# Will this change to a Trainium2 kernel pass its check?

The kernel runs 3 model parts in a row (cnx2, whispe, mpt1b) on the 8 cores of one Trainium2 chip. It is written with Tile and Bass and kept as a source tree under src/, which a build step joins into one file. The check builds it, runs it in the instruction-level simulator with the race detector on, and compares the outputs with a reference. The source before the change passes.

## The change

~~~diff
--- a/src/cnx2/plan.py
+++ b/src/cnx2/plan.py
@@ -3,7 +3,7 @@
 from concourse.expressions_rust import smax, smin
 from src.cnx2.config import C, F, G, HALO, HID, OWN, ROWS, T, TAPS
 from src.common import columns, rows
-from src.common.state import BF, F32, P, spread
+from src.common.state import BF, F32, P, spread, whole
 TAP_VECTORS = ("cnx2_taps0",)
 VECTORS = ("cnx2_g_a0", "cnx2_b_a0", "cnx2_b_up0", "cnx2_grn0")
 def plan(p):
@@ -36,21 +36,24 @@
     p.add("c_yt", [P, C], BF, "attn", "oproj")
 def front_loads(k):
     first = smin(smax(k.pid * OWN - HALO, 0), T - ROWS)
-    k.stream.load(k.t("c_x")[:], k.ins["cnx2_x"][bass.ds(first, ROWS), :])
     shift = np.array([[3.0]] + [[0.0]] * 6 + [[-3.0]], np.float32)
     table = k.nc.inline_tensor(shift, name="cnx2_shift")
-    k.stream.load(k.t("c_shift")[:], spread(table[bass.ds(k.pid, 1), :], [P, 1]))
+    return [
+        whole(k, "c_x", k.ins["cnx2_x"][bass.ds(first, ROWS), :]),
+        whole(k, "c_shift", spread(table[bass.ds(k.pid, 1), :], [P, 1])),
+    ]
 def up_loads(k):
-    k.stream.load(k.t("c_wup")[:], k.ins["cnx2_w_up0"][:, :].rearrange("(g p) f -> p g f", p=P))
+    return [whole(k, "c_wup", k.ins["cnx2_w_up0"][:, :].rearrange("(g p) f -> p g f", p=P))]
 def scale_loads(k):
-    k.stream.load(k.t("c_ls")[:], spread(k.ins["cnx2_ls0"][:].unsqueeze(0), [P, C]))
-    k.stream.load(k.t("c_lrow")[:], k.ins["cnx2_b_down0"][:].unsqueeze(0))
+    return [
+        whole(k, "c_ls", spread(k.ins["cnx2_ls0"][:].unsqueeze(0), [P, C])),
+        whole(k, "c_lrow", k.ins["cnx2_b_down0"][:].unsqueeze(0)),
+    ]
 def down_loads(k):
-    k.stream.load(k.t("c_wdn")[:], k.ins["cnx2_w_down0"][:, :].rearrange("(f p) c -> p f c", p=P))
+    return [whole(k, "c_wdn", k.ins["cnx2_w_down0"][:, :].rearrange("(f p) c -> p f c", p=P))]
 def residual_loads(k):
-    x = k.ins["cnx2_x"]
-    for at, i in enumerate((4, 5, 4, 5, 0, 1, 2, 3)):
-        k.stream.load(k.t("c_xr")[16 * at : 16 * at + 16, :], x[bass.ds(k.pid * 16 + 128 * i, 16), :])
+    x, r = k.ins["cnx2_x"], k.t("c_xr")
+    return [[(r, r[16 * at : 16 * at + 16, :], x[bass.ds(k.pid * 16 + 128 * i, 16), :]) for at, i in enumerate((4, 5, 4, 5, 0, 1, 2, 3))]]
 def views(k, names):
     v = [k.ins[n] for n in names]
     return [x[:].rearrange("(n p) -> n p", p=P) if len(x.shape) == 1 else x[:, :].rearrange("j (g p) -> (j g) p", p=P) for x in v]
--- a/src/cnx2/up.py
+++ b/src/cnx2/up.py
@@ -9,8 +9,7 @@
         tiles = [(2 * wave + a, n, k.bank(4 * wave + 2 * a + n, [P, N], F32, "up")) for a in range(2) for n in range(2)]
         for chunk in range(2):
             if wave == 0 and chunk == 1:
-                k.stream.after(last)
-                window()
+                window(last)
             for f, n, ps in tiles:
                 for i in range(4):
                     g = 4 * chunk + i
--- a/src/common/columns.py
+++ b/src/common/columns.py
@@ -3,11 +3,15 @@
     p.add(f"{name}_rows", [rows, P], BF, "start", "norm0")
     p.add(f"{name}_b", [P, rows], BF, "start", last)
     p.add(f"{name}_f", [P, rows], F32, "start", last)
+def copies(k, name, vectors):
+    rows, at, out = k.t(f"{name}_rows"), 0, []
+    for v in vectors:
+        out.append((rows, rows[at : at + v.shape[0], :], v))
+        at += v.shape[0]
+    return out
 def load(k, name, vectors, engine):
-    rows, at = k.t(f"{name}_rows"), 0
-    for v in vectors:
-        engine.dma_start(rows[at : at + v.shape[0], :], v)
-        at += v.shape[0]
+    for _, out, src in copies(k, name, vectors):
+        engine.dma_start(out, src)
 def turn(k, name, vectors, bank):
     rows = k.t(f"{name}_rows")
     total = sum(v.shape[0] for v in vectors)
--- a/src/common/consts.py
+++ b/src/common/consts.py
@@ -1,6 +1,6 @@
 import numpy as np
 from concourse import bass, mybir
-from src.common.state import BF, F32, P
+from src.common.state import BF, F32, P, whole
 EQ = mybir.AluOpType.is_equal
 def plan(p):
     p.add("ident", [P, P], BF, "start", "end")
@@ -43,12 +43,14 @@
         for j in range(8):
             b[r, 8 * r + j, j] = 1
     return q.reshape(P, 4, 64), h.reshape(P, 2, 8), b
-def load(k):
+def loads(k):
     q, h, b = pick_tables()
     both = np.concatenate([q.reshape(P, 256), h.reshape(P, 16)], axis=1)
-    k.stream.load(k.t("pick_f")[:], k.nc.inline_tensor(both, name="pick_table")[:, :])
     table = k.nc.inline_tensor(b, name="pick_b_table")
-    k.stream.load(k.t("pick_b")[:], table[bass.ds(k.pid, 1), :, :].rearrange("o b j -> (o b) j"))
+    return [
+        whole(k, "pick_f", k.nc.inline_tensor(both, name="pick_table")[:, :]),
+        whole(k, "pick_b", table[bass.ds(k.pid, 1), :, :].rearrange("o b j -> (o b) j")),
+    ]
 def cast(k):
     k.dve.tensor_copy(k.t("pick_q")[:].rearrange("p i n -> p (i n)"), k.t("pick_f")[:, :256])
     k.dve.tensor_copy(k.t("pick_h")[:].rearrange("p h j -> p (h j)"), k.t("pick_f")[:, 256:])
--- a/src/common/filler.py
+++ /dev/null
@@ -1,11 +0,0 @@
-class Filler:
-    def __init__(self):
-        self.steps = []
-    def add(self, *steps):
-        self.steps += steps
-    def take(self, n=1):
-        for _ in range(min(n, len(self.steps))):
-            self.steps.pop(0)()
-    def rest(self):
-        self.take(len(self.steps))
-
--- a/src/common/state.py
+++ b/src/common/state.py
@@ -15,6 +15,9 @@
         return self.arena.get(name)
     def bank(self, first, shape, dtype=F32, name="ps"):
         return self.arena.bank(first, shape, dtype, name)
+def whole(k, name, src):
+    t = k.t(name)
+    return [(t, t[:], src)]
 def spread(ap, shape):
     return ap.broadcast_to(list(shape))
 
--- a/src/common/stream.py
+++ b/src/common/stream.py
@@ -1,14 +1,21 @@
 from concourse import mybir
 SYNC = mybir.DependencyInfo(mybir.DependencyClass.Sync, mybir.DependencyReason.DATA)
+RING = 32
+PER_COPY = 16
 class Stream:
     def __init__(self, k):
-        self.k, self.gate = k, None
-    def after(self, instruction):
-        self.gate = instruction
-    def load(self, tile, src):
-        d = self.k.sp.dma_start(tile, src)
-        if self.gate is not None:
-            self.k.tc.add_manual_dep(d.ins, self.gate.ins.name, SYNC, reason="window of the stream")
-            self.gate = None
-        return d
+        self.k, self.turn = k, 0
+        self.ring = [k.tc.alloc_semaphore(f"stream_{i}") for i in range(RING)]
+    def window(self, name, entries, after=None):
+        done = {}
+        with self.k.tc.tile_critical(name=f"stream_{name}", done=done) as section:
+            if after is not None:
+                self.k.tc.add_manual_dep(section, after.ins.name, SYNC, reason="window of the stream")
+            for copies in entries:
+                sem = self.ring[self.turn % RING]
+                self.turn += 1
+                for _, out, src in copies:
+                    self.k.sp.dma_start(out, src).then_inc(sem, PER_COPY)
+                tiles = list({id(t): t for t, _, _ in copies}.values())
+                done[(sem, PER_COPY * len(copies))] = tiles
 
--- a/src/mpt1b/plan.py
+++ b/src/mpt1b/plan.py
@@ -1,18 +1,18 @@
 from src.common import columns
-from src.common.state import BF, F32, P
+from src.common.state import BF, F32, P, whole
 from src.mpt1b.config import B, CHUNKS, COLS, E, G, HPC, PAIRS, PAST, RUN
 VECTORS = ("mpt1b_g_a",)
 ROWS = 2 * G
 def plan(p):
-    p.add("m_wraw", [P, 2 * G, 3, COLS], BF, "attn", "norm3")
-    p.add("m_w", [P, G, 3, COLS], BF, "oproj", "qkv3")
-    p.add("m_wtmp", [P, 3, COLS], F32, "oproj", "norm3")
-    p.add("m_wo", [P, 2 * G, COLS], BF, "ffn", "oproj3")
+    p.add("m_wraw", [P, 2 * G, 3, COLS], BF, "down", "qkv")
+    p.add("m_w", [P, G, 3, COLS], BF, "turn", "qkv3")
+    p.add("m_wtmp", [P, 3, COLS], F32, "turn", "qkv")
+    p.add("m_wo", [P, 2 * G, COLS], BF, "oproj", "oproj3")
     turned = (("start", "norm0", "norm0"), ("start", "norm0", "norm0"), ("up", "grn", "grn"), ("up", "norm1", "turn"))
     for i, (loaded, begin, end) in enumerate(turned):
         p.add(f"m_k{i}", [P, CHUNKS // 4, RUN, E], BF, loaded, end)
         p.add(f"m_kT{i}", [E, PAIRS // 4, PAST], BF, begin, "scores")
-        p.add(f"m_v{i}", [P, PAIRS // 4, E], BF, "ffn", "mix")
+        p.add(f"m_v{i}", [P, PAIRS // 4, E], BF, "attn", "mix")
     p.add("m_slope", [PAIRS, 1], BF, "start", "norm0")
     p.add("m_nslope", [PAIRS, 1], F32, "start", "norm0")
     p.add("m_alibi", [PAIRS, PAST + 1], F32, "start", "scores")
@@ -32,17 +32,15 @@
     p.add("m_own", [B, COLS], BF, "oproj3", "end")
 def key_loads(k, quarters):
     past = k.ins["mpt1b_k_past"][:, :, :, :].flatten().rearrange("(q c p j e) -> q p c j e", q=4, p=P, j=RUN, e=E)
-    for i in quarters:
-        k.stream.load(k.t(f"m_k{i}")[:], past[i])
+    return [whole(k, f"m_k{i}", past[i]) for i in quarters]
 def weight_loads(k):
-    w = k.ins
-    for i, n in enumerate("qkv"):
-        k.stream.load(k.t("m_wraw")[:, :, i, :], w[f"mpt1b_w_{n}"][:, :].rearrange("(g p) f -> p g f", p=P))
-def value_loads(k):
-    for i in range(4):
-        k.stream.load(k.t(f"m_v{i}")[:], k.ins["mpt1b_v_past"][i * B // 4 : (i + 1) * B // 4, :, :, :].rearrange("b h s e -> s (b h) e"))
+    w = k.t("m_wraw")
+    return [[(w, w[:, :, i, :], k.ins[f"mpt1b_w_{n}"][:, :].rearrange("(g p) f -> p g f", p=P)) for i, n in enumerate("qkv")]]
+def value_loads(k, quarters):
+    past = k.ins["mpt1b_v_past"]
+    return [whole(k, f"m_v{i}", past[i * B // 4 : (i + 1) * B // 4, :, :, :].rearrange("b h s e -> s (b h) e")) for i in quarters]
 def project_loads(k):
-    k.stream.load(k.t("m_wo")[:], k.ins["mpt1b_w_o"][:, :].rearrange("(g p) f -> p g f", p=P))
+    return [whole(k, "m_wo", k.ins["mpt1b_w_o"][:, :].rearrange("(g p) f -> p g f", p=P))]
 def views(k):
     return [k.ins[v][:].rearrange("(n p) -> n p", p=P) for v in VECTORS]
 
--- a/src/schedule.py
+++ b/src/schedule.py
@@ -3,7 +3,6 @@
 from src.cnx2 import plan as cplan
 from src.common import columns, consts, deliver, exchange, gains, rows
 from src.common.arena import Arena, Plan
-from src.common.filler import Filler
 from src.common.state import Ctx
 from src.mpt1b import kcache, mix, scores
 from src.mpt1b import oproj as moproj
@@ -50,18 +49,14 @@
     taps_v, cv, wv = cplan.views(k, cplan.TAP_VECTORS), cplan.views(k, cplan.VECTORS), wplan.views(k) + mplan.views(k)
     columns.load(k, "ct", taps_v, k.act)
     k.pid = k.sp.partition_id()
-    cplan.front_loads(k)
+    k.stream.window("front", cplan.front_loads(k) + cplan.up_loads(k) + mplan.key_loads(k, (0, 1)))
     consts.make(k)
     conv.offsets(k)
     consts.warm(k, 8, 6)
     columns.load(k, "cv", cv, k.act)
     kcache.slopes(k, k.act)
-    cplan.up_loads(k)
-    columns.load(k, "wm", wv, k.sp)
-    mplan.key_loads(k, (0, 1))
-    consts.load(k)
-    cplan.residual_loads(k)
-    cplan.scale_loads(k)
+    small = consts.loads(k) + cplan.residual_loads(k) + cplan.scale_loads(k) + [columns.copies(k, "wm", wv)]
+    k.stream.window("small", small)
     (taps,), (taps_b,) = columns.turn(k, "ct", taps_v, 7)
     diagonals = conv.diagonals(k, taps, taps_b)
     next(diagonals)
@@ -86,10 +81,9 @@
 def first_layer(k, x, c_grn, keys):
     alternate(keys[:16])
     consts.warm(k, 4, 6)
-    def window():
-        cplan.down_loads(k)
-        mplan.key_loads(k, (2, 3))
-        wplan.attention_loads(k)
+    def window(after):
+        loads = cplan.down_loads(k) + mplan.key_loads(k, (2, 3)) + wplan.attention_loads(k)
+        k.stream.window("up", loads, after)
     up.up(k, pieces(k.t("rx_a"), 2, 96), window, lambda: finish.bias_rows(k))
     consts.table(k, EXP)
     y0 = finish.begin(k, slice(64, 128), (6, 7))
@@ -104,8 +98,7 @@
         for i in range(4):
             first = down.down(k, part, half, i, i, i)
             if half == i == 0:
-                k.stream.after(first)
-                wplan.project_loads(k)
+                k.stream.window("down", mplan.weight_loads(k), first)
         x.scatter_rows(recv[:, half, :, :].rearrange("p i c -> p (i c)"), part[:, half, :, :].rearrange("p i c -> p (i c)"))
     return y0
 def second_layer(k, x, y0, vectors, keys):
@@ -128,14 +121,24 @@
     gather_groups(k, x, h1T, k.t("w_h1"))
     for half, ps in enumerate(y0):
         k.act.copy(k.t("c_y0")[OWN, 512 * half : 512 * half + 512], ps)
-    alternate(keys[25:])
+    joins = mqkv.joins(k, m_g)
+    for i, step in enumerate(keys[25:]):
+        step("act")
+        if i < 5:
+            joins[i]()
+    x.scatter_rows(recvt.rearrange("p h i c -> p (h i c)"), partt[:].rearrange("p h i c -> p (h i c)"))
     x.gather_rows(k.t("rx_y0")[:], k.t("c_y0")[64:80, :])
-    x.scatter_rows(recvt.rearrange("p h i c -> p (h i c)"), partt[:].rearrange("p h i c -> p (h i c)"))
     consts.warm(k, 8, 5)
-    qkv.qkv(k, h1T)
-    wplan.forward_loads(k)
-    mplan.weight_loads(k)
+    last = qkv.project(k, h1T)
+    for step in joins[5:]:
+        step()
+    k.stream.window("attn", wplan.project_loads(k) + wplan.forward_loads(k) + mplan.value_loads(k, (0, 1)), last)
+    qkv.finish(k)
     qkv.turn_v(k, 5)
+    yt = finish.begin(k, slice(0, 32), (2, 3))
+    for half in range(2):
+        finish.sums(k, yt, half, recvt[:, half, :, :])
+        k.act.copy(k.t("c_yt")[64:96, 512 * half : 512 * half + 512], yt[half])
     attn.attend(k)
     x.scatter(k.t("rx_mix")[:], k.t("w_mix")[:].rearrange("p s a t -> p s (a t)"))
     k.pool.tensor_copy(k.t("c_y0")[LOW, :], k.t("rx_y0")[LOW, :])
@@ -144,25 +147,17 @@
     x2 = oproj.begin(k, (0, 1))
     for step in gains.scale(k, k.t("w_wup"), g_m):
         step()
-    yt = finish.begin(k, slice(0, 32), (2, 3))
-    for half in range(2):
-        finish.sums(k, yt, half, recvt[:, half, :, :])
-        k.act.copy(k.t("c_yt")[64:96, 512 * half : 512 * half + 512], yt[half])
-    oproj.project(k, x2, k.t("rx_mix"))
-    fill = Filler()
-    fill.add(*mqkv.joins(k, m_g))
-    fill.take(2)
+    deliver.rows(k, x, "tx_0", k.t("c_y0"), 4, k.outs[0][:512, :])
+    deliver.rows(k, x, "tx_1", k.t("c_yt"), 2, k.outs[0][512:, :])
+    last = oproj.project(k, x2, k.t("rx_mix"))
+    k.stream.window("oproj", mplan.value_loads(k, (2, 3)) + mplan.project_loads(k), last)
     n = rows.normalize(k, "w_n2", x2, slice(0, 128), 1e-5)
     rows.turn(k, n, slice(0, 128), (4, 5), [(k.t("w_h2c"), LOW), (k.t("w_h2o"), OWN)])
-    gather_groups(k, x, pieces(k.t("rx_b"), 2, 64), k.t("w_h2o"))
     ffn.up_crit(k, (2, 3))
     oproj.keep(k, x2)
-    fill.take(1)
     ffn.down_crit(k, 6)
     x.scatter_tokens(k.t("rx_crit")[:], k.t("w_partc")[:])
-    deliver.rows(k, x, "tx_0", k.t("c_y0"), 4, k.outs[0][:512, :])
-    deliver.rows(k, x, "tx_1", k.t("c_yt"), 2, k.outs[0][512:, :])
-    fill.take(1)
+    gather_groups(k, x, pieces(k.t("rx_b"), 2, 64), k.t("w_h2o"))
     y1c = wfinish.begin(k, (0, 1), 0, 8, k.t("pick_b")[:])
     wfinish.crit_sums(k, y1c, k.t("rx_crit")[:])
     n = rows.normalize(k, "w_n3", y1c, slice(0, 8), 1e-5)
@@ -172,16 +167,11 @@
     k.dve.tensor_copy(k.t("w_y1c")[:, 512:1024], y1c[1])
     rows.turn(k, k.t("w_y1c")[:], slice(0, 8), (6, 7), [(n3T[:, 1, :, :], slice(0, 8))])
     x.gather(k.t("rx_n3")[:].rearrange("p r a t -> p r (a t)"), n3T[:].rearrange("p a g j -> p (a g j)"))
-    fill.rest()
 def last_part(k, x):
     h2T, part = pieces(k.t("rx_b"), 2, 64), k.t("w_part")
     recv = k.t("rx_c")[:].rearrange("p (h i c) -> p h i c", h=2, i=4)
     for f in range(4):
-        last = ffn.up(k, f, h2T, 2 + f % 2)
-        if f == 0:
-            k.stream.after(last)
-            mplan.value_loads(k)
-            mplan.project_loads(k)
+        ffn.up(k, f, h2T, 2 + f % 2)
     consts.table(k, EXP)
     n3 = k.t("rx_n3")
     mqkv.qkv(k, n3, 6)
--- a/src/whispe/attn.py
+++ b/src/whispe/attn.py
@@ -14,37 +14,37 @@
     m = k.t("w_m")
     k.dve.tensor_reduce(m[:, 0, i : i + 1], ps[:], AX, MAX, negate=True)
     k.act.activation(k.t("w_p")[:, t, h, :], ps[:], EXP, bias=m[:, 0, i : i + 1], accum_out=m[:, 1, i : i + 1])
-def divide(k, i):
-    t, h = STEPS[i]
-    p, m = k.t("w_p")[:, t, h, :], k.t("w_m")
-    k.dve.reciprocal(m[:, 2, i : i + 1], m[:, 1, i : i + 1])
-    k.dve.tensor_scalar(p, p, m[:, 2, i : i + 1], None, MUL)
 def turn(k, i):
     t, h = STEPS[i]
     ps = k.bank(5 + i % 2, [P, R, P], BF, "turn")
     for r in range(R):
         k.pe.transpose(ps[:, r, :], k.t("w_p")[:, t, h, r * P : (r + 1) * P], k.t("ident")[:])
     (k.dve.tensor_copy if i % 4 == 3 else k.act.copy)(k.t("w_pT")[:, t, h, :, :], ps[:])
-def mix(k, t):
-    v, pT, out = k.t("w_v"), k.t("w_pT"), k.t("w_mix")
-    ps = k.bank(7, [P, P], F32, "mix")
-    for h in range(HPC):
-        at = slice(h * E, h * E + E)
-        for r in range(R):
-            k.pe.matmul(ps[at, :], v[:, r, at], pT[:, t, h, r, :], start=r == 0, stop=r == R - 1)
-    k.dve.tensor_copy(out[:, :, 1, 16 * t : 16 * t + 16], ps[:].rearrange("p (s q) -> p s q", q=16))
+def mix(k, i, ps):
+    t, h = STEPS[i]
+    at, m = slice(h * E, h * E + E), k.t("w_m")
+    for r in range(R):
+        k.pe.matmul(ps[:, at], k.t("w_pT")[:, t, h, r, :], k.t("w_v")[:, r, at], start=r == 0, stop=r == R - 1)
+    k.dve.reciprocal(m[:, 2, i : i + 1], m[:, 1, i : i + 1])
+    k.dve.tensor_scalar(k.t("w_rows")[:, t, at], ps[:, at], m[:, 2, i : i + 1], None, MUL)
+def place(k, t):
+    out = k.t("w_mix")
+    ps = k.bank(3, [P, P], BF, "mixT")
+    k.pe.transpose(ps[:], k.t("w_rows")[:, t, :], k.t("ident")[:])
+    k.act.copy(out[:, :, 1, 16 * t : 16 * t + 16], ps[:].rearrange("p (s q) -> p s q", q=16))
     if t == 0:
-        k.dve.tensor_copy(k.t("w_mixc")[:], ps[:, 0:64])
-        k.pool.tensor_copy(out[:, :, 0, :], spread(k.t("w_mixc")[:].unsqueeze(1), [P, 8, 64]))
+        k.act.copy(out[:, :, 0, :], spread(ps[:, 0:64].unsqueeze(1), [P, 8, 64]))
 def attend(k):
     n = len(STEPS)
-    for i in range(n + 2):
+    for i in range(n + 5):
         if i < n:
             exponent(k, i, scores(k, i))
-        if 1 <= i <= n:
-            divide(k, i - 1)
-        if i >= 2:
+        if 2 <= i < n + 2:
             turn(k, i - 2)
-            if i % 2:
-                mix(k, (i - 2) // 2)
+        if 3 <= i < n + 3:
+            if (i - 3) % HPC == 0:
+                rows = k.bank((7, 2)[(i - 3) // HPC % 2], [P, P], F32, "mix")
+            mix(k, i - 3, rows)
+        if i >= 5 and (i - 5) % HPC == HPC - 1:
+            place(k, (i - 5) // HPC)
 
--- a/src/whispe/oproj.py
+++ b/src/whispe/oproj.py
@@ -12,7 +12,8 @@
     w = k.t("w_wo")
     for h, ps in enumerate(halves):
         for r in range(8):
-            k.pe.matmul(ps, mix[:, r, :], w[:, r, 512 * h : 512 * h + 512], start=False, stop=r == 7)
+            last = k.pe.matmul(ps, mix[:, r, :], w[:, r, 512 * h : 512 * h + 512], start=False, stop=r == 7)
+    return last
 def keep(k, halves):
     for h, ps in enumerate(halves):
         k.act.copy(k.t("w_x2")[:, 512 * h : 512 * h + 512], ps)
--- a/src/whispe/plan.py
+++ b/src/whispe/plan.py
@@ -1,17 +1,17 @@
 from src.common import columns, rows
-from src.common.state import BF, F32, P
+from src.common.state import BF, F32, P, whole
 from src.whispe.config import C, F, G, HID, HPC, OWN, R, T
 VECTORS = ("whispe_g_a", "whispe_b_a", "whispe_g_m", "whispe_b_m", "whispe_b_q", "whispe_b_k", "whispe_b_v", "whispe_b_up")
 ROWS = 4 * G + 3 + F
 def plan(p):
     p.add("w_wqkv", [P, G, 3, P], BF, "up", "qkv")
-    p.add("w_wo", [P, 8, C], BF, "down", "oproj")
+    p.add("w_wo", [P, 8, C], BF, "qkv", "oproj")
     p.add("w_wup", [P, G, HID], BF, "qkv", "ffn")
     p.add("w_wdn", [P, F, C], BF, "qkv", "mix")
     p.add("w_bqkv", [P, 3], F32, "start", "qkv")
     p.add("w_bup", [P, F], F32, "start", "ffn")
-    p.add("w_bo", [1, C], BF, "down", "oproj")
-    p.add("w_bd", [1, C], BF, "down", "end")
+    p.add("w_bo", [1, C], BF, "qkv", "oproj")
+    p.add("w_bd", [1, C], BF, "qkv", "end")
     rows.plan(p, "w_n1", "norm1", "norm1")
     p.add("w_h1", [P, G, OWN], BF, "norm1", "qkv")
     for n in "qkv":
@@ -20,8 +20,8 @@
     p.add("w_m", [P, 3, HPC * R], F32, "attn", "attn")
     p.add("w_p", [P, R, HPC, T], BF, "attn", "attn")
     p.add("w_pT", [P, R, HPC, R, P], BF, "attn", "attn")
+    p.add("w_rows", [P, R, P], BF, "attn", "attn")
     p.add("w_mix", [P, 8, 2, OWN], BF, "attn", "oproj")
-    p.add("w_mixc", [P, OWN], BF, "attn", "attn")
     p.add("w_x2", [P, C], F32, "oproj", "end")
     rows.plan(p, "w_n2", "norm2", "norm2")
     p.add("w_h2c", [P, G, OWN], BF, "norm2", "crit")
@@ -35,17 +35,19 @@
     p.add("w_part", [P, 2, 4, 512], BF, "scores", "end")
     p.add("w_y1", [P, C], BF, "end", "end")
 def attention_loads(k):
-    w = k.ins
-    for i, n in enumerate("qkv"):
-        k.stream.load(k.t("w_wqkv")[:, :, i, :], w[f"whispe_w_{n}"][:, :].rearrange("(g p) f -> p g f", p=P))
+    w = k.t("w_wqkv")
+    return [[(w, w[:, :, i, :], k.ins[f"whispe_w_{n}"][:, :].rearrange("(g p) f -> p g f", p=P)) for i, n in enumerate("qkv")]]
 def project_loads(k):
-    k.stream.load(k.t("w_wo")[:], k.ins["whispe_w_o"][:, :].rearrange("(r p) c -> p r c", p=P))
-    for t, n in (("w_bo", "whispe_b_o"), ("w_bd", "whispe_b_down")):
-        k.stream.load(k.t(t)[:], k.ins[n][:].unsqueeze(0))
+    return [
+        whole(k, "w_wo", k.ins["whispe_w_o"][:, :].rearrange("(r p) c -> p r c", p=P)),
+        whole(k, "w_bo", k.ins["whispe_b_o"][:].unsqueeze(0)),
+        whole(k, "w_bd", k.ins["whispe_b_down"][:].unsqueeze(0)),
+    ]
 def forward_loads(k):
-    w = k.ins
-    k.stream.load(k.t("w_wup")[:], w["whispe_w_up"][:, :].rearrange("(g p) f -> p g f", p=P))
-    k.stream.load(k.t("w_wdn")[:], w["whispe_w_down"][:, :].rearrange("(f p) c -> p f c", p=P))
+    return [
+        whole(k, "w_wup", k.ins["whispe_w_up"][:, :].rearrange("(g p) f -> p g f", p=P)),
+        whole(k, "w_wdn", k.ins["whispe_w_down"][:, :].rearrange("(f p) c -> p f c", p=P)),
+    ]
 def views(k):
     return [k.ins[v][:].rearrange("(n p) -> n p", p=P) for v in VECTORS]
 
--- a/src/whispe/qkv.py
+++ b/src/whispe/qkv.py
@@ -7,8 +7,8 @@
         for g in range(G):
             k.pe.matmul(ps[:, i : i + 1], w[:, g, i, :], narrow[:, g : g + 1], start=g == 0, stop=g == G - 1)
     k.dve.tensor_tensor(k.t("w_bqkv")[:], ps[:], own, ADD)
-def qkv(k, h1T):
-    ps = {n: k.bank(bank, [P, T], F32, n) for _, n, bank, _ in ORDER}
+def project(k, h1T):
+    ps = k.held = {n: k.bank(bank, [P, T], F32, n) for _, n, bank, _ in ORDER}
     for chunk in range(2):
         for at, n, _, _ in ORDER:
             for i in range(4):
@@ -16,9 +16,11 @@
                 rhs = h1T[:, chunk, :, i, :].rearrange("p r (i q) -> p i r q", q=16)
                 last = k.pe.matmul(ps[n][:], k.t("w_wqkv")[:, g, at, :], rhs, start=g == 0, stop=g == G - 1)
             if chunk == 1 and n == "k":
-                k.stream.after(last)
+                mark = last
+    return mark
+def finish(k):
     for at, n, _, scale in ORDER:
-        k.dve.tensor_scalar(k.t(f"w_{n}T")[:], ps[n][:], k.t("w_bqkv")[:, at : at + 1], scale, ADD, MUL)
+        k.dve.tensor_scalar(k.t(f"w_{n}T")[:], k.held[n][:], k.t("w_bqkv")[:, at : at + 1], scale, ADD, MUL)
 def turn_v(k, bank):
     ps = k.bank(bank, [P, R, P], BF, "v")
     for r in range(R):
~~~

## Review

The diff replaces per-load stream transfers by critical sections with a ring of 32 semaphores. This look asks how src/schedule.py orders phases, banks and loads before the change.

~~~text
$ cat -n src/schedule.py | sed -n '1,80p'
1	from concourse import mybir
2	from src.cnx2 import conv, down, finish, grn, up
3	from src.cnx2 import plan as cplan
4	from src.common import columns, consts, deliver, exchange, gains, rows
5	from src.common.arena import Arena, Plan
6	from src.common.filler import Filler
7	from src.common.state import Ctx
8	from src.mpt1b import kcache, mix, scores
9	from src.mpt1b import oproj as moproj
10	from src.mpt1b import plan as mplan
11	from src.mpt1b import qkv as mqkv
12	from src.whispe import attn, ffn, oproj, qkv
13	from src.whispe import finish as wfinish
14	from src.whispe import plan as wplan
15	STAGES = (
16	    "start conv norm0 up grn down tail norm1 turn qkv attn oproj norm2 crit norm3 ffn qkv3 scores softmax mix oproj3 end"
17	).split()
18	OWN, LOW = slice(64, 128), slice(0, 64)
19	EXP, GELU = mybir.ActivationFunctionType.Exp, mybir.ActivationFunctionType.Gelu_apprx_tanh
20	def plan_all():
21	    p = Plan(STAGES)
22	    consts.plan(p)
23	    exchange.plan(p)
24	    deliver.plan(p)
25	    cplan.plan(p)
26	    wplan.plan(p)
27	    mplan.plan(p)
28	    columns.plan(p, "wm", wplan.ROWS + mplan.ROWS, "crit")
29	    return p
30	def run(tc, ins, outs):
31	    plan = plan_all()
32	    print("SBUF bytes a partition:", plan.place())
33	    with tc.sbuf_pool(name="arena", bufs=1) as sbuf, tc.psum_pool(name="banks", bufs=1) as psum:
34	        k = Ctx(tc, ins, outs, Arena(plan, sbuf, psum))
35	        with exchange.Exchange(k) as x, tc.manual_schedule():
36	            c_grn, vectors = front(k, x)
37	            keys = kcache.turns(k, (4, 5))
38	            y0 = first_layer(k, x, c_grn, keys)
39	            second_layer(k, x, y0, vectors, keys)
40	            last_part(k, x)
41	def pieces(t, c, n):
42	    return t[:, : c * 32 * n].rearrange("p (c r g t) -> p c r g t", c=c, r=8, g=4)
43	def gather_groups(k, x, out, own):
44	    for c in range(2):
45	        x.gather(out[:, c, :, :, :].rearrange("p r g t -> p r (g t)"), own[:, 4 * c : 4 * c + 4, :].rearrange("p g t -> p (g t)"))
46	def alternate(steps):
47	    for i, step in enumerate(steps):
48	        step("dve" if i % 2 else "act")
49	def front(k, x):
50	    taps_v, cv, wv = cplan.views(k, cplan.TAP_VECTORS), cplan.views(k, cplan.VECTORS), wplan.views(k) + mplan.views(k)
51	    columns.load(k, "ct", taps_v, k.act)
52	    k.pid = k.sp.partition_id()
53	    cplan.front_loads(k)
54	    consts.make(k)
55	    conv.offsets(k)
56	    consts.warm(k, 8, 6)
57	    columns.load(k, "cv", cv, k.act)
58	    kcache.slopes(k, k.act)
59	    cplan.up_loads(k)
60	    columns.load(k, "wm", wv, k.sp)
61	    mplan.key_loads(k, (0, 1))
62	    consts.load(k)
63	    cplan.residual_loads(k)
64	    cplan.scale_loads(k)
65	    (taps,), (taps_b,) = columns.turn(k, "ct", taps_v, 7)
66	    diagonals = conv.diagonals(k, taps, taps_b)
67	    next(diagonals)
68	    conv.selection(k)
69	    conv.turn(k)
70	    next(diagonals, None)
71	    consts.make_rest(k)
72	    halves = conv.convolve(k)
73	    n = rows.normalize(k, "c_n", halves, slice(0, 96), 1e-6)
74	    rows.turn(k, n, slice(0, 96), (4, 5), [(k.t("c_h"), slice(0, 96))])
75	    gather_groups(k, x, pieces(k.t("rx_a"), 2, 96), k.t("c_h"))
76	    (c_ga, _, c_bup, c_grn), (_, c_ba, _, _) = columns.turn(k, "cv", cv, 7)
77	    gains.bias(k, k.t("c_bup")[:], k.t("c_wup"), c_ba, c_bup, 6)
78	    for step in gains.scale(k, k.t("c_wup"), c_ga):
79	        step()
80	    vectors = columns.turn(k, "wm", wv, 7)
~~~

The first lines of src/schedule.py showed the order of the front phase up to line 80. This look asks how src/common/arena.py places tiles, shares bytes between them and hands out banks.

~~~text
$ cat -n src/common/arena.py | sed -n '1,80p'
1	from concourse import mybir
2	SBUF_BYTES = 207 * 1024
3	BANK = 2048
4	SIZE = {mybir.dt.bfloat16: 2, mybir.dt.float32: 4}
5	class Spec:
6	    def __init__(self, name, shape, dtype, first, last):
7	        self.name, self.shape, self.dtype, self.first, self.last = name, list(shape), dtype, first, last
8	        n = SIZE[dtype]
9	        for d in shape[1:]:
10	            n *= d
11	        self.bytes = -(-n // 32) * 32
12	        self.offset = None
13	    def meets(self, other):
14	        return self.first <= other.last and other.first <= self.last
15	class Plan:
16	    def __init__(self, stages):
17	        self.order = {s: i for i, s in enumerate(stages)}
18	        self.specs = {}
19	    def add(self, name, shape, dtype, first, last):
20	        assert name not in self.specs, name
21	        self.specs[name] = Spec(name, shape, dtype, self.order[first], self.order[last])
22	    def _first_fit(self, order):
23	        done = []
24	        for s in order:
25	            at = 0
26	            for o in sorted((o for o in done if o.meets(s)), key=lambda o: o.offset):
27	                if at + s.bytes <= o.offset:
28	                    break
29	                at = max(at, o.offset + o.bytes)
30	            s.offset = at
31	            done.append(s)
32	        return max(s.offset + s.bytes for s in done)
33	    def place(self):
34	        specs = list(self.specs.values())
35	        keys = (
36	            lambda s: (-(s.last - s.first) * s.bytes, s.name),
37	            lambda s: (-s.bytes, s.first - s.last, s.name),
38	            lambda s: (s.first - s.last, -s.bytes, s.name),
39	            lambda s: (-(s.bytes // 4096), s.first - s.last, s.name),
40	            lambda s: (s.first, -s.last, -s.bytes, s.name),
41	            lambda s: (-s.last, s.first, -s.bytes, s.name),
42	        )
43	        best = min(range(len(keys)), key=lambda i: self._first_fit(sorted(specs, key=keys[i])))
44	        top = self._first_fit(sorted(specs, key=keys[best]))
45	        assert top <= SBUF_BYTES, f"the plan needs {top} bytes of each partition"
46	        return top
47	class Arena:
48	    def __init__(self, plan, sbuf, psum):
49	        self.plan, self.sbuf, self.psum, self.made = plan, sbuf, psum, {}
50	    def get(self, name):
51	        if name not in self.made:
52	            s = self.plan.specs[name]
53	            self.made[name] = self.sbuf.tile(s.shape, s.dtype, name=name, offset=s.offset)
54	        return self.made[name]
55	    def bank(self, first, shape, dtype=mybir.dt.float32, name="ps"):
56	        return self.psum.tile(list(shape), dtype, name=f"{name}_b{first}", offset=first * BANK)
~~~

This look asks how src/whispe/attn.py assigns its banks and steps, since the change adds banks 2 and 3 to those of the attention.

~~~text
$ cat -n src/whispe/attn.py | sed -n '1,50p'
1	from concourse import mybir
2	from src.common.state import AX, BF, F32, MAX, MUL, P, spread
3	from src.whispe.config import E, HPC, R, T
4	EXP = mybir.ActivationFunctionType.Exp
5	STEPS = [(t, h) for t in range(R) for h in range(HPC)]
6	def scores(k, i):
7	    t, h = STEPS[i]
8	    at = slice(h * E, h * E + E)
9	    ps = k.bank((0, 1, 4)[i % 3], [P, T], F32, "scores")
10	    k.pe.matmul(ps[:], k.t("w_qT")[at, t * P : (t + 1) * P], k.t("w_kT")[at, :], start=True, stop=True)
11	    return ps
12	def exponent(k, i, ps):
13	    t, h = STEPS[i]
14	    m = k.t("w_m")
15	    k.dve.tensor_reduce(m[:, 0, i : i + 1], ps[:], AX, MAX, negate=True)
16	    k.act.activation(k.t("w_p")[:, t, h, :], ps[:], EXP, bias=m[:, 0, i : i + 1], accum_out=m[:, 1, i : i + 1])
17	def divide(k, i):
18	    t, h = STEPS[i]
19	    p, m = k.t("w_p")[:, t, h, :], k.t("w_m")
20	    k.dve.reciprocal(m[:, 2, i : i + 1], m[:, 1, i : i + 1])
21	    k.dve.tensor_scalar(p, p, m[:, 2, i : i + 1], None, MUL)
22	def turn(k, i):
23	    t, h = STEPS[i]
24	    ps = k.bank(5 + i % 2, [P, R, P], BF, "turn")
25	    for r in range(R):
26	        k.pe.transpose(ps[:, r, :], k.t("w_p")[:, t, h, r * P : (r + 1) * P], k.t("ident")[:])
27	    (k.dve.tensor_copy if i % 4 == 3 else k.act.copy)(k.t("w_pT")[:, t, h, :, :], ps[:])
28	def mix(k, t):
29	    v, pT, out = k.t("w_v"), k.t("w_pT"), k.t("w_mix")
30	    ps = k.bank(7, [P, P], F32, "mix")
31	    for h in range(HPC):
32	        at = slice(h * E, h * E + E)
33	        for r in range(R):
34	            k.pe.matmul(ps[at, :], v[:, r, at], pT[:, t, h, r, :], start=r == 0, stop=r == R - 1)
35	    k.dve.tensor_copy(out[:, :, 1, 16 * t : 16 * t + 16], ps[:].rearrange("p (s q) -> p s q", q=16))
36	    if t == 0:
37	        k.dve.tensor_copy(k.t("w_mixc")[:], ps[:, 0:64])
38	        k.pool.tensor_copy(out[:, :, 0, :], spread(k.t("w_mixc")[:].unsqueeze(1), [P, 8, 64]))
39	def attend(k):
40	    n = len(STEPS)
41	    for i in range(n + 2):
42	        if i < n:
43	            exponent(k, i, scores(k, i))
44	        if 1 <= i <= n:
45	            divide(k, i - 1)
46	        if i >= 2:
47	            turn(k, i - 2)
48	            if i % 2:
49	                mix(k, (i - 2) // 2)
~~~

This look asks which stage each tile of src/mpt1b/plan.py spans, with m_wraw, m_w, m_wtmp, m_wo and m_v moved by the change.

~~~text
$ cat -n src/mpt1b/plan.py | sed -n '1,50p'
1	from src.common import columns
2	from src.common.state import BF, F32, P
3	from src.mpt1b.config import B, CHUNKS, COLS, E, G, HPC, PAIRS, PAST, RUN
4	VECTORS = ("mpt1b_g_a",)
5	ROWS = 2 * G
6	def plan(p):
7	    p.add("m_wraw", [P, 2 * G, 3, COLS], BF, "attn", "norm3")
8	    p.add("m_w", [P, G, 3, COLS], BF, "oproj", "qkv3")
9	    p.add("m_wtmp", [P, 3, COLS], F32, "oproj", "norm3")
10	    p.add("m_wo", [P, 2 * G, COLS], BF, "ffn", "oproj3")
11	    turned = (("start", "norm0", "norm0"), ("start", "norm0", "norm0"), ("up", "grn", "grn"), ("up", "norm1", "turn"))
12	    for i, (loaded, begin, end) in enumerate(turned):
13	        p.add(f"m_k{i}", [P, CHUNKS // 4, RUN, E], BF, loaded, end)
14	        p.add(f"m_kT{i}", [E, PAIRS // 4, PAST], BF, begin, "scores")
15	        p.add(f"m_v{i}", [P, PAIRS // 4, E], BF, "ffn", "mix")
16	    p.add("m_slope", [PAIRS, 1], BF, "start", "norm0")
17	    p.add("m_nslope", [PAIRS, 1], F32, "start", "norm0")
18	    p.add("m_alibi", [PAIRS, PAST + 1], F32, "start", "scores")
19	    p.add("m_y1", [P, 2, B], BF, "qkv3", "oproj3")
20	    p.add("m_qs", [E, HPC, B], F32, "qkv3", "scores")
21	    p.add("m_qT", [E, HPC, B], BF, "qkv3", "scores")
22	    p.add("m_qk", [E, B, HPC], F32, "qkv3", "scores")
23	    p.add("m_vT", [E, B, HPC], F32, "qkv3", "mix")
24	    p.add("m_sT", [P, PAIRS], F32, "scores", "scores")
25	    p.add("m_s", [PAIRS, PAST + 1], F32, "scores", "softmax")
26	    p.add("m_st", [PAIRS, 4], F32, "scores", "mix")
27	    p.add("m_p", [PAIRS, PAST], BF, "scores", "mix")
28	    p.add("m_pT", [PAST, PAIRS], BF, "scores", "mix")
29	    p.add("m_dg", [PAIRS, PAIRS], F32, "scores", "mix")
30	    p.add("m_new", [E, PAIRS], F32, "mix", "mix")
31	    p.add("m_mix", [E, HPC, B], BF, "mix", "oproj3")
32	    p.add("m_own", [B, COLS], BF, "oproj3", "end")
33	def key_loads(k, quarters):
34	    past = k.ins["mpt1b_k_past"][:, :, :, :].flatten().rearrange("(q c p j e) -> q p c j e", q=4, p=P, j=RUN, e=E)
35	    for i in quarters:
36	        k.stream.load(k.t(f"m_k{i}")[:], past[i])
37	def weight_loads(k):
38	    w = k.ins
39	    for i, n in enumerate("qkv"):
40	        k.stream.load(k.t("m_wraw")[:, :, i, :], w[f"mpt1b_w_{n}"][:, :].rearrange("(g p) f -> p g f", p=P))
41	def value_loads(k):
42	    for i in range(4):
43	        k.stream.load(k.t(f"m_v{i}")[:], k.ins["mpt1b_v_past"][i * B // 4 : (i + 1) * B // 4, :, :, :].rearrange("b h s e -> s (b h) e"))
44	def project_loads(k):
45	    k.stream.load(k.t("m_wo")[:], k.ins["mpt1b_w_o"][:, :].rearrange("(g p) f -> p g f", p=P))
46	def views(k):
47	    return [k.ins[v][:].rearrange("(n p) -> n p", p=P) for v in VECTORS]
~~~

Entries per window are 5, 6, 4, 1, 7 and 3 by the diff, 26 in total against RING of 32, so no semaphore of the ring repeats. Tile lifetimes are the next hazard: which stages does each tile of src/ span?

~~~text
$ grep -rnE 'p\.add\(|rows\.plan|columns\.plan|def plan|^[A-Z][A-Z_, ]* = .*[0-9]' src
src/mpt1b/config.py:1:B, C, HEADS, E, PAST = 64, 2048, 16, 128, 128
src/mpt1b/config.py:2:G = C // 256
src/mpt1b/config.py:3:HPC = HEADS // 8
src/mpt1b/config.py:5:COLS = C // 8
src/mpt1b/config.py:6:EPS = 1e-5
src/mpt1b/config.py:7:SCALE = 0.088388348
src/mpt1b/config.py:8:RUN = 4
src/mpt1b/plan.py:4:VECTORS = ("mpt1b_g_a",)
src/mpt1b/plan.py:5:ROWS = 2 * G
src/mpt1b/plan.py:6:def plan(p):
src/mpt1b/plan.py:7:    p.add("m_wraw", [P, 2 * G, 3, COLS], BF, "attn", "norm3")
src/mpt1b/plan.py:8:    p.add("m_w", [P, G, 3, COLS], BF, "oproj", "qkv3")
src/mpt1b/plan.py:9:    p.add("m_wtmp", [P, 3, COLS], F32, "oproj", "norm3")
src/mpt1b/plan.py:10:    p.add("m_wo", [P, 2 * G, COLS], BF, "ffn", "oproj3")
src/mpt1b/plan.py:13:        p.add(f"m_k{i}", [P, CHUNKS // 4, RUN, E], BF, loaded, end)
src/mpt1b/plan.py:14:        p.add(f"m_kT{i}", [E, PAIRS // 4, PAST], BF, begin, "scores")
src/mpt1b/plan.py:15:        p.add(f"m_v{i}", [P, PAIRS // 4, E], BF, "ffn", "mix")
src/mpt1b/plan.py:16:    p.add("m_slope", [PAIRS, 1], BF, "start", "norm0")
src/mpt1b/plan.py:17:    p.add("m_nslope", [PAIRS, 1], F32, "start", "norm0")
src/mpt1b/plan.py:18:    p.add("m_alibi", [PAIRS, PAST + 1], F32, "start", "scores")
src/mpt1b/plan.py:19:    p.add("m_y1", [P, 2, B], BF, "qkv3", "oproj3")
src/mpt1b/plan.py:20:    p.add("m_qs", [E, HPC, B], F32, "qkv3", "scores")
src/mpt1b/plan.py:21:    p.add("m_qT", [E, HPC, B], BF, "qkv3", "scores")
src/mpt1b/plan.py:22:    p.add("m_qk", [E, B, HPC], F32, "qkv3", "scores")
src/mpt1b/plan.py:23:    p.add("m_vT", [E, B, HPC], F32, "qkv3", "mix")
src/mpt1b/plan.py:24:    p.add("m_sT", [P, PAIRS], F32, "scores", "scores")
src/mpt1b/plan.py:25:    p.add("m_s", [PAIRS, PAST + 1], F32, "scores", "softmax")
src/mpt1b/plan.py:26:    p.add("m_st", [PAIRS, 4], F32, "scores", "mix")
src/mpt1b/plan.py:27:    p.add("m_p", [PAIRS, PAST], BF, "scores", "mix")
src/mpt1b/plan.py:28:    p.add("m_pT", [PAST, PAIRS], BF, "scores", "mix")
src/mpt1b/plan.py:29:    p.add("m_dg", [PAIRS, PAIRS], F32, "scores", "mix")
src/mpt1b/plan.py:30:    p.add("m_new", [E, PAIRS], F32, "mix", "mix")
src/mpt1b/plan.py:31:    p.add("m_mix", [E, HPC, B], BF, "mix", "oproj3")
src/mpt1b/plan.py:32:    p.add("m_own", [B, COLS], BF, "oproj3", "end")
src/cnx2/config.py:1:T, C, H, TAPS = 768, 1024, 4096, 7
src/cnx2/config.py:2:G = C // 128
src/cnx2/config.py:3:OWN = T // 8
src/cnx2/config.py:4:HALO = TAPS // 2
src/cnx2/config.py:5:ROWS = OWN + 2 * HALO
src/cnx2/config.py:6:HID = H // 8
(163 lines in all)
~~~

This look asks how src/common/exchange.py orders its sends, receives and semaphores, since the change reorders gather_rows, scatter_rows, gather_groups and deliver.rows.

~~~text
$ cat -n src/common/exchange.py | sed -n '1,80p'
1	from src.common import deliver
2	from src.common.state import BF, F32, P
3	GROUPS = [list(range(8))]
4	COUNT = 24
5	def plan(p):
6	    p.add("rx_a", [P, 6144], BF, "start", "end")
7	    p.add("rx_b", [P, 4096], BF, "start", "end")
8	    p.add("rx_c", [P, 4096], BF, "start", "end")
9	    p.add("rx_grn", [P, 8], F32, "start", "end")
10	    p.add("rx_y0", [P, 1024], BF, "start", "end")
11	    p.add("rx_mix", [P, 8, P], BF, "start", "end")
12	    p.add("rx_crit", [P, 512], BF, "start", "end")
13	    p.add("rx_n3", [P, 8, 2, 64], BF, "start", "end")
14	    p.add("rx_mix3", [P, 8, P], BF, "start", "end")
15	    p.add("rx_y2", [64, 8, 256], BF, "start", "end")
16	BUFFERS = ("rx_a", "rx_b", "rx_c", "rx_grn", "rx_y0", "rx_mix", "rx_crit", "rx_n3", "rx_mix3", "rx_y2")
17	class Exchange:
18	    def __init__(self, k):
19	        self.k, self.used = k, 0
20	        self.block = k.tc.collective(replica_groups=GROUPS, shared_outs=[k.t(b)[:] for b in BUFFERS + deliver.BUFFERS], sems=COUNT)
21	    def __enter__(self):
22	        self.cc = self.block.__enter__()
23	        return self
24	    def __exit__(self, *e):
25	        return self.block.__exit__(*e)
26	    def slot(self):
27	        self.used += 1
28	        return self.cc.sems[self.used - 1]
29	    def _send(self, out, in_, **pattern):
30	        sem = self.slot()
31	        inc = self.cc.remote_dma_broadcast_einops(out, in_, remote_sem=sem, **pattern)
32	        self.cc.wait_inc(sem, inc, acquire=[out])
33	    def gather(self, out, in_):
34	        self._send(out, in_, repeat="R p f -> S p R f")
35	    def scatter(self, out, in_):
36	        self._send(out, in_, rearrange="R p S f -> S p R f")
37	    def scatter_rows(self, out, in_):
38	        self._send(out, in_, rearrange="R (S q) f -> S (R q) f")
39	    def gather_rows(self, out, in_):
40	        self._send(out, in_, repeat="R q f -> S (R q) f")
41	    def scatter_tokens(self, out, in_):
42	        self._send(out, in_, rearrange="R (h S j) f -> S (R h j) f", sizes=dict(h=2, j=8))
~~~

This look asks which tiles and buffers src/common/deliver.py uses, since the change moves both of its first deliveries ahead of oproj.project.

~~~text
$ cat -n src/common/deliver.py | sed -n '1,50p'
1	from concourse import bass, mybir
2	from concourse.libnrt import get_dma_mask_from_physical, logical_to_physical_core_id
3	from src.common.state import BF, P
4	POOL, SP = mybir.EngineType.Pool, mybir.EngineType.SP
5	NODE_CORES = 128
6	def plan(p):
7	    p.add("tx_0", [P, 4, 1024], BF, "start", "end")
8	    p.add("tx_1", [P, 2, 1024], BF, "start", "end")
9	BUFFERS = ("tx_0", "tx_1")
10	def route(arm):
11	    first = logical_to_physical_core_id(arm.logical - arm.logical % 8)
12	    return first % 8, arm.pa.rid, get_dma_mask_from_physical(logical_to_physical_core_id(arm.logical), first)
13	def engines(arm, s):
14	    base = arm.logical - arm.logical % 8
15	    return bin(get_dma_mask_from_physical(logical_to_physical_core_id(base + s), logical_to_physical_core_id(base))).count("1")
16	def rows(k, x, name, y, n, out):
17	    buf, cc, sem = k.t(name), x.cc, x.slot()
18	    for i in range(n):
19	        k.sp.dma_start(out[128 * i : 128 * i + 16, :], y[64 + 16 * i : 80 + 16 * i, :])
20	    for arm in k.tc.SwitchCoreId([POOL, SP], n=NODE_CORES):
21	        r = arm.logical % 8
22	        if r:
23	            pid, rid, mask = route(arm)
24	            to = lambda i: bass.Dst(buf[16 * r : 16 * r + 16, i, :], rid=rid, pnc=pid, write_sem=sem.sem)
25	            pieces = [([bass.Src(y[64 + 16 * i : 80 + 16 * i, :])], [to(i)]) for i in range(n)]
26	            cc.remote_dma_fused([bass.RemoteDMATransfer(pieces=pieces, dma_engine_mask=mask)])
27	        else:
28	            cc.wait_inc(sem, sum(engines(arm, s) for s in range(1, 8)), acquire=[buf[:]])
29	            k.sp.dma_start(out.rearrange("(i p) c -> p i c", p=P)[16:, :, :], buf[16:, :, :])
~~~

This look asks which tiles src/cnx2/plan.py spans over which stages.

~~~text
$ cat -n src/cnx2/plan.py | sed -n '1,60p'
1	import numpy as np
2	from concourse import bass
3	from concourse.expressions_rust import smax, smin
4	from src.cnx2.config import C, F, G, HALO, HID, OWN, ROWS, T, TAPS
5	from src.common import columns, rows
6	from src.common.state import BF, F32, P, spread
7	TAP_VECTORS = ("cnx2_taps0",)
8	VECTORS = ("cnx2_g_a0", "cnx2_b_a0", "cnx2_b_up0", "cnx2_grn0")
9	def plan(p):
10	    columns.plan(p, "ct", TAPS * G, "conv")
11	    columns.plan(p, "cv", 2 * G + 2 * F, "grn")
12	    p.add("c_x", [ROWS, C], BF, "start", "conv")
13	    p.add("c_shift", [P, 1], F32, "start", "conv")
14	    p.add("c_iota", [P, ROWS], F32, "start", "conv")
15	    p.add("c_sel", [P, ROWS], BF, "start", "conv")
16	    p.add("c_xT", [P, G, ROWS], BF, "conv", "conv")
17	    p.add("c_diag", [P, G, TAPS, P], BF, "start", "conv")
18	    rows.plan(p, "c_n", "conv", "norm0")
19	    p.add("c_h", [P, G, OWN], BF, "norm0", "up")
20	    p.add("c_wup", [P, G, HID], BF, "start", "up")
21	    p.add("c_bup", [P, F], F32, "start", "up")
22	    p.add("c_wdn", [P, F, C], BF, "start", "tail")
23	    p.add("c_ls", [P, C], BF, "start", "grn")
24	    p.add("c_lrow", [1, C], BF, "start", "grn")
25	    p.add("c_brow", [1, C], F32, "up", "grn")
26	    p.add("c_bhi", [1, C], BF, "up", "attn")
27	    p.add("c_blo", [1, C], BF, "up", "attn")
28	    p.add("c_xr", [P, C], BF, "start", "attn")
29	    p.add("c_hid", [P, F, T], BF, "up", "tail")
30	    p.add("c_junk", [P, 384], BF, "up", "up")
31	    p.add("c_ss", [P, 2, F], F32, "up", "grn")
32	    p.add("c_g", [P, 24], F32, "grn", "grn")
33	    p.add("c_part", [P, 2, 4, 512], BF, "down", "norm1")
34	    p.add("c_partt", [P, 2, 2, 512], BF, "tail", "attn")
35	    p.add("c_y0", [P, C], BF, "norm1", "oproj")
36	    p.add("c_yt", [P, C], BF, "attn", "oproj")
37	def front_loads(k):
38	    first = smin(smax(k.pid * OWN - HALO, 0), T - ROWS)
39	    k.stream.load(k.t("c_x")[:], k.ins["cnx2_x"][bass.ds(first, ROWS), :])
40	    shift = np.array([[3.0]] + [[0.0]] * 6 + [[-3.0]], np.float32)
41	    table = k.nc.inline_tensor(shift, name="cnx2_shift")
42	    k.stream.load(k.t("c_shift")[:], spread(table[bass.ds(k.pid, 1), :], [P, 1]))
43	def up_loads(k):
44	    k.stream.load(k.t("c_wup")[:], k.ins["cnx2_w_up0"][:, :].rearrange("(g p) f -> p g f", p=P))
45	def scale_loads(k):
46	    k.stream.load(k.t("c_ls")[:], spread(k.ins["cnx2_ls0"][:].unsqueeze(0), [P, C]))
47	    k.stream.load(k.t("c_lrow")[:], k.ins["cnx2_b_down0"][:].unsqueeze(0))
48	def down_loads(k):
49	    k.stream.load(k.t("c_wdn")[:], k.ins["cnx2_w_down0"][:, :].rearrange("(f p) c -> p f c", p=P))
50	def residual_loads(k):
51	    x = k.ins["cnx2_x"]
52	    for at, i in enumerate((4, 5, 4, 5, 0, 1, 2, 3)):
53	        k.stream.load(k.t("c_xr")[16 * at : 16 * at + 16, :], x[bass.ds(k.pid * 16 + 128 * i, 16), :])
54	def views(k, names):
55	    v = [k.ins[n] for n in names]
56	    return [x[:].rearrange("(n p) -> n p", p=P) if len(x.shape) == 1 else x[:, :].rearrange("j (g p) -> (j g) p", p=P) for x in v]
~~~

The plan lines in src/cnx2, src/mpt1b and exchange were read; the change puts m_v0 to m_v3 and w_rows beside w_p and w_pT in the stage attn. Hazards now named: bytes in stage attn against SBUF_BYTES, w_bqkv read in finish after m_v0 and m_v1 are created, w_h2o sent later, and banks 2, 3 and 7. This look asks which spans the whispe tiles have.

~~~text
$ cat -n src/whispe/plan.py | sed -n '1,54p'
1	from src.common import columns, rows
2	from src.common.state import BF, F32, P
3	from src.whispe.config import C, F, G, HID, HPC, OWN, R, T
4	VECTORS = ("whispe_g_a", "whispe_b_a", "whispe_g_m", "whispe_b_m", "whispe_b_q", "whispe_b_k", "whispe_b_v", "whispe_b_up")
5	ROWS = 4 * G + 3 + F
6	def plan(p):
7	    p.add("w_wqkv", [P, G, 3, P], BF, "up", "qkv")
8	    p.add("w_wo", [P, 8, C], BF, "down", "oproj")
9	    p.add("w_wup", [P, G, HID], BF, "qkv", "ffn")
10	    p.add("w_wdn", [P, F, C], BF, "qkv", "mix")
11	    p.add("w_bqkv", [P, 3], F32, "start", "qkv")
12	    p.add("w_bup", [P, F], F32, "start", "ffn")
13	    p.add("w_bo", [1, C], BF, "down", "oproj")
14	    p.add("w_bd", [1, C], BF, "down", "end")
15	    rows.plan(p, "w_n1", "norm1", "norm1")
16	    p.add("w_h1", [P, G, OWN], BF, "norm1", "qkv")
17	    for n in "qkv":
18	        p.add(f"w_{n}T", [P, T], BF, "qkv", "attn")
19	    p.add("w_v", [P, R, P], BF, "qkv", "attn")
20	    p.add("w_m", [P, 3, HPC * R], F32, "attn", "attn")
21	    p.add("w_p", [P, R, HPC, T], BF, "attn", "attn")
22	    p.add("w_pT", [P, R, HPC, R, P], BF, "attn", "attn")
23	    p.add("w_mix", [P, 8, 2, OWN], BF, "attn", "oproj")
24	    p.add("w_mixc", [P, OWN], BF, "attn", "attn")
25	    p.add("w_x2", [P, C], F32, "oproj", "end")
26	    rows.plan(p, "w_n2", "norm2", "norm2")
27	    p.add("w_h2c", [P, G, OWN], BF, "norm2", "crit")
28	    p.add("w_h2o", [P, G, OWN], BF, "norm2", "ffn")
29	    p.add("w_hidc", [P, F, OWN], BF, "crit", "crit")
30	    p.add("w_partc", [P, 512], BF, "crit", "norm3")
31	    p.add("w_y1c", [8, C], BF, "norm3", "end")
32	    rows.plan(p, "w_n3", "norm3", "norm3")
33	    p.add("w_n3T", [P, 2, G, 8], BF, "norm3", "qkv3")
34	    p.add("w_hid", [P, F, T], BF, "ffn", "mix")
35	    p.add("w_part", [P, 2, 4, 512], BF, "scores", "end")
36	    p.add("w_y1", [P, C], BF, "end", "end")
37	def attention_loads(k):
38	    w = k.ins
39	    for i, n in enumerate("qkv"):
40	        k.stream.load(k.t("w_wqkv")[:, :, i, :], w[f"whispe_w_{n}"][:, :].rearrange("(g p) f -> p g f", p=P))
41	def project_loads(k):
42	    k.stream.load(k.t("w_wo")[:], k.ins["whispe_w_o"][:, :].rearrange("(r p) c -> p r c", p=P))
43	    for t, n in (("w_bo", "whispe_b_o"), ("w_bd", "whispe_b_down")):
44	        k.stream.load(k.t(t)[:], k.ins[n][:].unsqueeze(0))
45	def forward_loads(k):
46	    w = k.ins
47	    k.stream.load(k.t("w_wup")[:], w["whispe_w_up"][:, :].rearrange("(g p) f -> p g f", p=P))
48	    k.stream.load(k.t("w_wdn")[:], w["whispe_w_down"][:, :].rearrange("(f p) c -> p f c", p=P))
49	def views(k):
50	    return [k.ins[v][:].rearrange("(n p) -> n p", p=P) for v in VECTORS]
~~~

This look asks which tiles the files under src/common plan, with shapes and stages, for the byte count of stage attn.

~~~text
$ grep -rnE 'p\.add\(|^[A-Z, ]+ = |Stream\(|self\.(tc|nc|sp|stream) ' src/common
src/common/arena.py:3:BANK = 2048
src/common/arena.py:4:SIZE = {mybir.dt.bfloat16: 2, mybir.dt.float32: 4}
src/common/stream.py:2:SYNC = mybir.DependencyInfo(mybir.DependencyClass.Sync, mybir.DependencyReason.DATA)
src/common/rows.py:3:IDENTITY = mybir.ActivationFunctionType.Identity
src/common/rows.py:5:    p.add(f"{name}_st", [P, 16], F32, first, last)
src/common/rows.py:6:    p.add(f"{name}_n", [P, 1024], BF, first, last)
src/common/state.py:3:BF = mybir.dt.bfloat16
src/common/state.py:5:ADD, SUB, MUL, MAX, POW = (getattr(mybir.AluOpType, x) for x in ("add", "subtract", "mult", "max", "pow"))
src/common/state.py:6:AX = mybir.AxisListType.X
src/common/state.py:7:CORES = 8
src/common/state.py:8:P = 128
src/common/state.py:12:        self.stream = Stream(self)
src/common/state.py:13:        self.pe, self.act, self.dve, self.pool, self.sp = self.nc.tensor, self.nc.scalar, self.nc.vector, self.nc.gpsimd, self.nc.sync
src/common/consts.py:4:EQ = mybir.AluOpType.is_equal
src/common/consts.py:6:    p.add("ident", [P, P], BF, "start", "end")
src/common/consts.py:7:    p.add("ident_f", [P, P], F32, "start", "end")
src/common/consts.py:8:    p.add("ones_f", [P, P], F32, "start", "end")
src/common/consts.py:9:    p.add("ones_b", [1, P], BF, "start", "end")
src/common/consts.py:10:    p.add("idle", [P, 512], BF, "start", "end")
src/common/consts.py:11:    p.add("half", [P, 4], F32, "start", "grn")
src/common/consts.py:12:    p.add("minus_half", [P, 1], F32, "start", "end")
src/common/consts.py:13:    p.add("pick_f", [P, 272], F32, "start", "norm0")
src/common/consts.py:14:    p.add("pick_q", [P, 4, 64], BF, "start", "end")
src/common/consts.py:15:    p.add("spare", [P, 1], F32, "start", "end")
src/common/consts.py:16:    p.add("pick_h", [P, 2, 8], BF, "start", "end")
src/common/consts.py:17:    p.add("pick_b", [P, 8], F32, "start", "end")
src/common/columns.py:3:    p.add(f"{name}_rows", [rows, P], BF, "start", "norm0")
src/common/columns.py:4:    p.add(f"{name}_b", [P, rows], BF, "start", last)
src/common/columns.py:5:    p.add(f"{name}_f", [P, rows], F32, "start", last)
src/common/exchange.py:3:GROUPS = [list(range(8))]
src/common/exchange.py:4:COUNT = 24
src/common/exchange.py:6:    p.add("rx_a", [P, 6144], BF, "start", "end")
src/common/exchange.py:7:    p.add("rx_b", [P, 4096], BF, "start", "end")
src/common/exchange.py:8:    p.add("rx_c", [P, 4096], BF, "start", "end")
src/common/exchange.py:9:    p.add("rx_grn", [P, 8], F32, "start", "end")
src/common/exchange.py:10:    p.add("rx_y0", [P, 1024], BF, "start", "end")
src/common/exchange.py:11:    p.add("rx_mix", [P, 8, P], BF, "start", "end")
src/common/exchange.py:12:    p.add("rx_crit", [P, 512], BF, "start", "end")
src/common/exchange.py:13:    p.add("rx_n3", [P, 8, 2, 64], BF, "start", "end")
src/common/exchange.py:14:    p.add("rx_mix3", [P, 8, P], BF, "start", "end")
(46 lines in all)
~~~

This look asks for the constants of src/whispe that fix the tile sizes, and for the bank table ORDER of the projection.

~~~text
$ grep -rnE '^[A-Z][A-Za-z_, ]* = ' src/whispe
src/whispe/config.py:1:T, C, H, HEADS, E = 512, 1024, 4096, 16, 64
src/whispe/config.py:2:G = C // 128
src/whispe/config.py:3:OWN = T // 8
src/whispe/config.py:4:HPC = HEADS // 8
src/whispe/config.py:5:HID = H // 8
src/whispe/config.py:6:F = HID // 128
src/whispe/config.py:7:R = T // 128
src/whispe/config.py:8:EPS = 1e-5
src/whispe/config.py:9:SCALE = 0.125
src/whispe/config.py:10:SHARDS = {
src/whispe/attn.py:4:EXP = mybir.ActivationFunctionType.Exp
src/whispe/attn.py:5:STEPS = [(t, h) for t in range(R) for h in range(HPC)]
src/whispe/plan.py:4:VECTORS = ("whispe_g_a", "whispe_b_a", "whispe_g_m", "whispe_b_m", "whispe_b_q", "whispe_b_k", "whispe_b_v", "whispe_b_up")
src/whispe/plan.py:5:ROWS = 4 * G + 3 + F
src/whispe/ffn.py:4:GELU = mybir.ActivationFunctionType.Gelu_apprx_tanh
src/whispe/qkv.py:3:ORDER = ((1, "k", 0, 1.0), (0, "q", 1, SCALE), (2, "v", 4, 1.0))
~~~

The plan and config lines were shown; bytes in stage attn depend on PAIRS of src/mpt1b/config.py. This look asks for PAIRS and CHUNKS.

~~~text
$ grep -rnE 'PAIRS =|CHUNKS|^P = ' src/mpt1b
src/mpt1b/kcache.py:3:from src.mpt1b.config import B, CHUNKS, E, HPC, PAIRS, PAST, RUN
src/mpt1b/kcache.py:6:        quarter, c = n // (CHUNKS // 4), n % (CHUNKS // 4)
src/mpt1b/kcache.py:13:    return [lambda *engine, n=n: step(n, *engine) for n in range(CHUNKS)]
src/mpt1b/config.py:4:PAIRS = B * HPC
src/mpt1b/config.py:9:CHUNKS = PAIRS // RUN
src/mpt1b/plan.py:3:from src.mpt1b.config import B, CHUNKS, COLS, E, G, HPC, PAIRS, PAST, RUN
src/mpt1b/plan.py:13:        p.add(f"m_k{i}", [P, CHUNKS // 4, RUN, E], BF, loaded, end)
~~~

The stage attn totals 211104 bytes against 211968, so placement weighs most. Does the check accept the changed kernel?

## Verdict

1. Loads of the stream become done= sections on ring semaphores; lifetimes, joins, deliveries and the attention order change.
2. Counts: entries 5+6+4+1+7+3 = 26, below RING 32, so no ring semaphore repeats. Each key is 16 times its copies, with its tile listed.
3. Memory weighs most. Live in attn: start-to-end tiles 57504, wm columns 352, cnx2 14336, whispe 60544, mpt1b 78368, sum 211104; limit 207*1024 = 211968. By hand, the size-first key (arena.py line 37) puts m_v0 to m_v2 (3*8192) exactly under m_wraw (24576) and leaves no large hole, so it likely fits. Small tiles were not all placed.
4. finish reads w_bqkv and is traced after the window that loads m_v0 and m_v1. If the size-first key is the one used, m_wraw fills their bytes in down to qkv, so w_bqkv is not there.
5. Banks: yt (2, 3) is copied out before attend takes 2 and 3; projections use 0, 1, 4; turn 5, 6; mix 7, 2. Each use follows the copy in traced order.
6. Attention: normalising query rows after the product, then transposing, gives the same w_mix up to rounding.
7. Queues: deliveries need c_y0 and c_yt, both traced earlier; w_h2o lives to ffn. SP's gates name earlier matmuls.

Forecast: passes.

## The check

~~~text
tile_stack_cnx2_whispe_mpt1b.py: 33 modules, 1110 lines
Relative error of output 0 in the simulator: 2.845e-03
Relative error of output 1 in the simulator: 4.492e-03
Relative error of output 2 in the simulator: 5.539e-03
1 passed
~~~

## What the pass rests on

The check passed, with relative errors up to 5.539e-03. The safety of a multi-copy load rests on the value listed in done. Where do lib/ files describe SemaphoreRace and the case of a wait that several DMAs' increments can meet?

~~~text
$ grep -rnE 'SemaphoreRace|semaphore race' lib/concourse
(library or docs, not printed)
~~~

This look asks whether src/common/stream.py holds the done line as in the diff, once only.

~~~text
$ cat -n src/common/stream.py | sed -n '1,22p'
1	from concourse import mybir
2	SYNC = mybir.DependencyInfo(mybir.DependencyClass.Sync, mybir.DependencyReason.DATA)
3	RING = 32
4	PER_COPY = 16
5	class Stream:
6	    def __init__(self, k):
7	        self.k, self.turn = k, 0
8	        self.ring = [k.tc.alloc_semaphore(f"stream_{i}") for i in range(RING)]
9	    def window(self, name, entries, after=None):
10	        done = {}
11	        with self.k.tc.tile_critical(name=f"stream_{name}", done=done) as section:
12	            if after is not None:
13	                self.k.tc.add_manual_dep(section, after.ins.name, SYNC, reason="window of the stream")
14	            for copies in entries:
15	                sem = self.ring[self.turn % RING]
16	                self.turn += 1
17	                for _, out, src in copies:
18	                    self.k.sp.dma_start(out, src).then_inc(sem, PER_COPY)
19	                tiles = list({id(t): t for t, _, _ in copies}.values())
20	                done[(sem, PER_COPY * len(copies))] = tiles
~~~

The lib grep pointed to race_detector.pyi line 42, where SemaphoreRace is a subclass of RaceCondition; those lines did not describe shared increments. Line 20 of src/common/stream.py stands once. What does the check say if a multi-copy tile is listed at 16?

Line 20 of src/common/stream.py lists a tile at 16 times the number of its copies. Several DMAs of one entry, such as the eight of c_xr or the three of w_wqkv, increment one semaphore, so only the full sum shows that all have landed. With the tile listed at 16, a reader can go on after a mixture of partial increments or after one copy, while other copies still write. For an entry of several copies the largest value stays listed with no tiles; for an entry of one copy both keys are the same and its tile stays listed. The race detector should then report a race on the first such tile, likely wm_rows or c_xr.

~~~diff
--- a/src/common/stream.py
+++ b/src/common/stream.py
@@ -17,5 +17,6 @@
                 for _, out, src in copies:
                     self.k.sp.dma_start(out, src).then_inc(sem, PER_COPY)
                 tiles = list({id(t): t for t, _, _ in copies}.values())
-                done[(sem, PER_COPY * len(copies))] = tiles
+                done[(sem, PER_COPY * len(copies))] = []
+                done[(sem, PER_COPY)] = tiles
 
~~~

The build should succeed and the run should end in the race detector: likely a SemaphoreRace, since increments of several DMAs can meet the wait for 16 on one stream semaphore; otherwise a RaceCondition on the loaded tile.

~~~text
tile_stack_cnx2_whispe_mpt1b.py: 33 modules, 1111 lines
E   concourse.bass_interp.WorkerRaceCondition: Worker process crashed during simulation: 1 (exit code 1), 2 (exit code 1), 3 (exit code 1), 4 (exit code 1), 5 (exit code 1), 6 (exit code 1), 7 (exit code 1), 8 (exit code 1)
E   Worker 1 raised bass_rust.SemaphoreRace: PE (I-2743) waits for semaphore $111 stream_10 >= 16, which can be met by SP (I-186) (incremented it to 16) and also by SP (I-189) (incremented it to 64): on hardware the wait may pass after either.
E   (The other workers' errors are in this exception's `raised`, and on stderr.)
1 failed
~~~

## Why

Line 20 of src/common/stream.py in the changed kernel lists each entry's tiles at 16 times its number of copies. The 26 entries take 26 of the 32 ring semaphores, so none serves two entries. The try listed the tiles at 16 instead. Worker 1 then raised SemaphoreRace: PE waited for stream_10 >= 16, which SP's I-186 (to 16) or I-189 (to 64) could meet. By the order of the entries, stream_10 belongs to wm_rows, filled by nine copies. The runs do not isolate the new lifetimes, the bank choices, the attention order or the moved deliveries; these only passed together. In these runs the changed kernel passed with tiles of several copies listed at the sum of their increments, and failed with them listed at the count of one copy.

Read before the verdict: src/schedule.py:1-80, src/common/arena.py:1-80, src/whispe/attn.py:1-50, src/mpt1b/plan.py:1-50, src/common/exchange.py:1-80, src/common/deliver.py:1-50, src/cnx2/plan.py:1-60, src/whispe/plan.py:1-54.
